# Will this change to a Trainium2 kernel pass its check?

The kernel runs 3 model parts in a row (dinov, qwen, clip) on the 8 cores of one Trainium2 chip. It is written with Tile and Bass and kept as a source tree under src/, which a build step joins into one file. The check builds it, runs it in the instruction-level simulator with the race detector on, and compares the outputs with a reference. The source before the change passes.

## The change

~~~diff
--- a/src/common/planner.py
+++ b/src/common/planner.py
@@ -37,6 +37,8 @@
         self.needs = () if self.cost is None else self.cost.needs
 NEVER = 1e9
 HOP = 0.08
+import os
+URGENT = [float(x) for x in os.environ.get("URGENT", "0,0,0,0,0,0,0").split(",")]
 SLACK = 0.1
 class Planner(Driver):
     def __init__(self, banks, priority, block):
@@ -67,12 +69,14 @@
             if at < NEVER:
                 tuned = self.priority.get(s.name, ())
                 i = s.index // self.block
-                options.append((at, tuned[i] if i < len(tuned) else c.rank, s.rank, s))
+                rank = tuned[i] if i < len(tuned) else c.rank
+                ahead = URGENT[min(int(rank), 6)] if c.ops[0][0] != "pe" else 0.0
+                options.append((at - ahead, rank, s.rank, s, at))
         assert options or not self.streams, [(s.name, s.needs) for s in self.streams]
         if options:
             first = min(o[0] for o in options)
             near = [o for o in options if o[0] <= first + SLACK]
-            self.now, _, _, s = min(near, key=lambda o: (o[1], o[0], o[2]))
+            *_, s, self.now = min(near, key=lambda o: (o[1], o[0], o[2]))
             return s
     def advance(self, s):
         c, t, held = s.cost, self.now, NEVER
~~~

## Review

The diff adds an os import, a URGENT list of seven zeros by default, and an index by rank plus c.ops[0][0] in the picker. How does src/common/planner.py define c.ops, c.rank and the tuned ranks, and who reads self.now?

~~~text
$ cat -n src/common/planner.py | sed -n '1,80p'
1	import math
2	from src.common.driver import Driver, Stream
3	class Cost:
4	    def __init__(
5	        self, *ops, join=False, side=False, bank=None, banks=1, hold=None, keep=False, free=False,
6	        needs=(), sets=None, lag=0.0, rank=5,
7	    ):
8	        self.ops, self.join, self.side, self.hold = ops, join, side, hold
9	        self.bank, self.banks, self.keep, self.free = bank, banks, keep, free
10	        self.needs, self.sets, self.lag, self.rank = needs, sets, lag, rank
11	def mm(n, count=1):
12	    return count * (n / 2000 + 0.0025)
13	def act(n, fixed=0.17):
14	    return fixed + 0.00083 * n
15	def dve(n, fixed=0.09):
16	    return fixed + 0.00104 * n
17	class ArrayClock:
18	    WINDOW, LOW, HIGH, SLOW = 3.4, 1.3, 2.4, 1.65
19	    def __init__(self):
20	        self.busy, self.end, self.warm = self.WINDOW, 0.0, True
21	    def run(self, start, cost):
22	        self.busy *= math.exp(-(start - self.end) / self.WINDOW)
23	        self.warm = self.warm and self.busy >= self.LOW
24	        took = cost if self.warm else cost * self.SLOW
25	        left = math.exp(-took / self.WINDOW)
26	        self.busy = round(self.busy * left + self.WINDOW * (1 - left), 9)
27	        self.warm = self.warm or self.busy > self.HIGH
28	        self.end = start + took
29	        return took
30	class Steps(Stream):
31	    def __init__(self, name, gen, order, index):
32	        super().__init__(gen, order, 0.0)
33	        self.name, self.done, self.holding, self.index = name, 0.0, [], index
34	        self.take_cost()
35	    def take_cost(self):
36	        self.cost = next(self.gen, None)
37	        self.needs = () if self.cost is None else self.cost.needs
38	NEVER = 1e9
39	HOP = 0.08
40	SLACK = 0.1
41	class Planner(Driver):
42	    def __init__(self, banks, priority, block):
43	        super().__init__()
44	        self.clock = dict.fromkeys(("pe", "act", "dve", "pool", "dma", "ring"), 0.0)
45	        self.banks = {tag: [[0.0] for _ in range(n)] for tag, n in banks.items()}
46	        self.array, self.priority, self.block = ArrayClock(), priority, block
47	        self.marks = [(0.0, None)]
48	        self.mark = None
49	    def due(self):
50	        marks = [(end, ins) for end, ins in self.marks if ins is not None and end <= self.now]
51	        return max(marks, key=lambda m: m[0])[1] if marks else None
52	    def spawn(self, name, gen, index=0):
53	        self.streams.append(Steps(name, gen, len(self.streams), index))
54	    def choose(self):
55	        self.streams = [s for s in self.streams if s.cost is not None]
56	        options = []
57	        for s in self.streams:
58	            c, at = s.cost, self.since(s)
59	            if at is None:
60	                continue
61	            if c.join or c.side:
62	                at = max(at, s.done + HOP)
63	            if not c.side:
64	                at = max(at, self.clock[c.ops[0][0]])
65	            if c.bank:
66	                at = max(at, *(cell[0] for cell in self.banks[c.bank][: c.banks]))
67	            if at < NEVER:
68	                tuned = self.priority.get(s.name, ())
69	                i = s.index // self.block
70	                options.append((at, tuned[i] if i < len(tuned) else c.rank, s.rank, s))
71	        assert options or not self.streams, [(s.name, s.needs) for s in self.streams]
72	        if options:
73	            first = min(o[0] for o in options)
74	            near = [o for o in options if o[0] <= first + SLACK]
75	            self.now, _, _, s = min(near, key=lambda o: (o[1], o[0], o[2]))
76	            return s
77	    def advance(self, s):
78	        c, t, held = s.cost, self.now, NEVER
79	        if c.sets and c.sets[0] in ("po", "hm", "pd", "out") : print("PLAN", c.sets, round(self.now, 1))
80	        for i, (engine, cost) in enumerate(c.ops):
~~~

The joining step is open. How does src/build.py treat import lines in the middle of a module and top-level names such as URGENT and os when it joins the files?

~~~text
$ cat -n src/build.py | sed -n '1,80p'
1	"""Joins the modules under src/ into the graded kernel file: python src/build.py [output file].
2	
3	The modules import each other as usual, by full path: "from src.common.arena import place", "from src.common import arena".
4	The walk starts at src/main.py. In the joined file each module's top-level names get the module's path as a prefix, so two
5	modules may use the same name. Not supported: "import *", imports of src modules inside a function, look-ups of a
6	module's names by string (globals(), getattr on a module), assignments to another module's names.
7	"""
8	import ast
9	import json
10	import sys
11	from pathlib import Path
12	
13	SRC = Path(__file__).resolve().parent
14	NAME = (SRC / "NAME").read_text().strip()
15	FUNCS = (ast.FunctionDef, ast.AsyncFunctionDef, ast.Lambda)
16	COMPS = (ast.ListComp, ast.SetComp, ast.DictComp, ast.GeneratorExp)
17	
18	
19	def path_of(module):
20	    return SRC.parent / (module.replace(".", "/") + ".py")
21	
22	
23	def bound(nodes):
24	    """Names that these statements bind in their own scope."""
25	    out, todo = set(), list(nodes)
26	    while todo:
27	        n = todo.pop()
28	        if isinstance(n, (ast.FunctionDef, ast.AsyncFunctionDef, ast.ClassDef)):
29	            out.add(n.name)
30	        elif isinstance(n, (ast.Import, ast.ImportFrom)):
31	            out |= {(a.asname or a.name).split(".")[0] for a in n.names}
32	        elif isinstance(n, COMPS):
33	            todo += [x for x in ast.walk(n) if isinstance(x, ast.NamedExpr)]
34	        elif not isinstance(n, ast.Lambda):
35	            if isinstance(n, ast.Name) and not isinstance(n.ctx, ast.Load):
36	                out.add(n.id)
37	            if isinstance(n, (ast.ExceptHandler, ast.MatchAs, ast.MatchStar)) and n.name:
38	                out.add(n.name)
39	            todo += ast.iter_child_nodes(n)
40	    return out
41	
42	
43	class Module:
44	    def __init__(self, name):
45	        self.name, self.text = name, path_of(name).read_text()
46	        self.tree = ast.parse(self.text, str(path_of(name)))
47	        self.prefix = "" if name == "src.main" else name.removeprefix("src.").replace(".", "_") + "__"
48	        self.names, self.modules, self.drop, self.edits, self.strong, self.futures = {}, {}, [], [], set(), []
49	        for n in ast.walk(self.tree):
50	            ours = isinstance(n, ast.ImportFrom) and (n.level or (n.module or "").split(".")[0] == "src")
51	            ours = ours or isinstance(n, ast.Import) and any(a.name.split(".")[0] == "src" for a in n.names)
52	            if ours and (n not in self.tree.body or getattr(n, "level", 0)):
53	                sys.exit(f"{path_of(name)}:{n.lineno}: import src modules at the top of the file, by full path")
54	            if ours:
55	                self.drop.append(n)
56	                for a in n.names:
57	                    if isinstance(n, ast.Import):
58	                        if not a.asname:
59	                            sys.exit(f"{path_of(name)}:{n.lineno}: write 'import {a.name} as x'")
60	                        self.modules[a.asname] = a.name
61	                    elif path_of(f"{n.module}.{a.name}").exists():
62	                        self.modules[a.asname or a.name] = f"{n.module}.{a.name}"
63	                    else:
64	                        self.names[a.asname or a.name] = (n.module, a.name, n.lineno)
65	            elif isinstance(n, ast.ImportFrom) and n.module == "__future__":
66	                self.drop.append(n)
67	        self.own = bound(n for n in self.tree.body if n not in self.drop)
68	        self.imports = list(dict.fromkeys([m for m, _, _ in self.names.values()] + list(self.modules.values())))
69	
70	    def resolve(self, name, at):
71	        if name in self.own:
72	            return self.name, self.prefix + name
73	        if name not in self.names:
74	            sys.exit(f"{at}: {self.name} has no name {name}")
75	        module, there, line = self.names[name]
76	        return load(module).resolve(there, f"{path_of(self.name)}:{line}")
77	
78	    def edit(self, line, col, old, new):
79	        if new != old:
80	            self.edits.append((line, col, old, new))
~~~

src/build.py prefixes each module's top-level names and records imports as bound names; the printed part does not show their rewriting. How do its remaining lines rewrite an import such as math or os, and the loop name inside a comprehension?

~~~text
$ cat -n src/build.py | sed -n '80,159p'
80	            self.edits.append((line, col, old, new))
81	
82	    def visit(self, n, scopes, top):
83	        """scopes: the local names of the enclosing functions; top: whether n runs when the module is loaded."""
84	        local = lambda name: any(name in s for s in scopes)
85	        at = f"{path_of(self.name)}:{getattr(n, 'lineno', 0)}"
86	        if isinstance(n, ast.Attribute) and isinstance(n.value, ast.Name) and n.value.id in self.modules and not local(n.value.id):
87	            assert isinstance(n.ctx, ast.Load) and n.lineno == n.end_lineno, f"{at}: not supported"
88	            home, new = load(self.modules[n.value.id]).resolve(n.attr, at)
89	            self.edits.append((n.lineno, n.col_offset, n.end_col_offset, new))
90	            top and self.strong.add(home)
91	            return
92	        if isinstance(n, ast.Name):
93	            if not local(n.id) and (n.id in self.own or n.id in self.names):
94	                home, new = self.resolve(n.id, at)
95	                self.edit(n.lineno, n.col_offset, n.id, new)
96	                top and self.strong.add(home)
97	            return
98	        if isinstance(n, (ast.Import, ast.ImportFrom)):
99	            if not scopes and self.prefix:
100	                for a in n.names:
101	                    short = (a.asname or a.name).split(".")[0]
102	                    if a.asname or "." not in a.name:
103	                        self.edits.append((a.lineno, a.col_offset, a.end_col_offset, f"{a.name} as {self.prefix}{short}"))
104	                    else:
105	                        self.edits.append((a.lineno, a.col_offset, a.end_col_offset, f"{a.name}, {short} as {self.prefix}{short}"))
106	            return
107	        if isinstance(n, ast.Global):
108	            self.edits.append((n.lineno, n.col_offset, n.end_col_offset, "global " + ", ".join(self.prefix + x for x in n.names)))
109	            return
110	        if isinstance(n, (ast.FunctionDef, ast.AsyncFunctionDef, ast.ClassDef)) and not local(n.name) and n.name in self.own:
111	            line = self.text.split("\n")[n.lineno - 1].encode()
112	            self.edit(n.lineno, line.index(n.name.encode(), line.index(b"class " if isinstance(n, ast.ClassDef) else b"def ", n.col_offset) + 4), n.name, self.prefix + n.name)
113	        if isinstance(n, FUNCS):
114	            a = n.args
115	            args = [*a.posonlyargs, *a.args, *a.kwonlyargs, *filter(None, (a.vararg, a.kwarg))]
116	            outer = [*a.defaults, *filter(None, a.kw_defaults), *getattr(n, "decorator_list", ())]
117	            outer += [x for x in (*(y.annotation for y in args), getattr(n, "returns", None)) if x]
118	            for x in outer:
119	                self.visit(x, scopes, top)
120	            body = n.body if isinstance(n.body, list) else [n.body]
121	            mine = bound(body) | {x.arg for x in args}
122	            mine -= {g for x in ast.walk(n) if isinstance(x, ast.Global) for g in x.names}
123	            inner = [s for s in scopes if not isinstance(s, frozenset)] + [mine]
124	            for x in body:
125	                self.visit(x, inner, False)
126	        elif isinstance(n, ast.ClassDef):
127	            for x in (*n.bases, *n.keywords, *n.decorator_list):
128	                self.visit(x, scopes, top)
129	            for x in n.body:
130	                self.visit(x, [*scopes, frozenset(bound(n.body))], top)
131	        elif isinstance(n, COMPS):
132	            self.visit(n.generators[0].iter, scopes, top)
133	            mine = {x.id for g in n.generators for x in ast.walk(g.target) if isinstance(x, ast.Name)}
134	            inner = [s for s in scopes if not isinstance(s, frozenset)] + [mine]
135	            for x in ast.iter_child_nodes(n):
136	                if x is n.generators[0]:
137	                    for y in (x.target, *x.ifs):
138	                        self.visit(y, inner, top)
139	                else:
140	                    self.visit(x, inner, top)
141	        else:
142	            for x in ast.iter_child_nodes(n):
143	                self.visit(x, scopes, top)
144	
145	    def joined(self):
146	        lines = [x.encode() for x in self.text.rstrip("\n").split("\n")]
147	        for line, col, old, new in sorted(set(self.edits), reverse=True):
148	            end = old if isinstance(old, int) else col + len(old.encode())
149	            lines[line - 1] = lines[line - 1][:col] + new.encode() + lines[line - 1][end:]
150	        for n in self.drop:
151	            lines[n.lineno - 1 : n.end_lineno] = [b""] * (n.end_lineno - n.lineno + 1)
152	        return [x.decode() for x in lines]
153	
154	
155	LOADED = {}
156	
157	
158	def load(name):
159	    if name not in LOADED:
~~~

Lines 54 to 76 of src/common/planner.py set self.now from the first tuple field, and line 64 reads c.ops[0][0] when c.side is false; empty ops on a side step stay possible. How does the rest of that file use self.now and c.ops?

~~~text
$ cat -n src/common/planner.py | sed -n '77,150p'
77	    def advance(self, s):
78	        c, t, held = s.cost, self.now, NEVER
79	        if c.sets and c.sets[0] in ("po", "hm", "pd", "out") : print("PLAN", c.sets, round(self.now, 1))
80	        for i, (engine, cost) in enumerate(c.ops):
81	            t = max(t + (HOP if i else 0), self.clock[engine])
82	            t += self.array.run(t, cost) if engine == "pe" else cost
83	            self.clock[engine] = t
84	            if i == (len(c.ops) - 1 if c.hold is None else c.hold):
85	                held = t
86	        if c.bank:
87	            taken = [[NEVER if c.keep else held] for _ in range(c.banks)]
88	            self.banks[c.bank] = self.banks[c.bank][c.banks :] + taken
89	            s.holding += taken if c.keep else []
90	        if c.free:
91	            for cell in s.holding:
92	                cell[0] = held
93	            s.holding = []
94	        if not c.side:
95	            s.at = self.now
96	        s.done = max(s.done, t)
97	        if c.sets:
98	            self.events[c.sets] = t + c.lag
99	        s.take_cost()
100	        s.index += 1
101	        self.marks.append((t, self.mark))
~~~

The new line reads c.ops[0][0] for side steps too, which the old line 63 skipped. Which lines of src/ build a Cost, and does any of them pass no positional operation or a rank that int() cannot take?

~~~text
$ grep -rnE 'Cost\(|side=True' src
src/qwen/ffn.py:109:    yield Cost(("pe", 0.1 * (hi - lo)), ("act", 0.5), join=True, rank=0)
src/qwen/ffn.py:115:    yield Cost(("pool", 0.5), join=True, rank=0, **last)
src/qwen/ffn.py:123:        yield Cost(("dve", 1.6), needs=[arrives], rank=0)
src/qwen/ffn.py:125:    yield Cost(("pool", 0.1), needs=[("rows",)], rank=0, sets=("landed",))
src/clip/stages.py:37:    yield Cost(("pool", 0.3), rank=2)
src/clip/stages.py:57:        yield Cost(("pool", 0.0), needs=[("landed",)])
src/clip/stages.py:72:            yield Cost(("pool", 0.0), needs=[("ha", l + 1, name)])
src/clip/stages.py:88:    yield Cost(("pool", 0.0), needs=[("used_up", 0, CHUNKS[0].name)], rank=9)
src/clip/stages.py:91:        yield Cost(("pool", 0.25), ("ring", 0.5), needs=needs, rank=9)
src/clip/stages.py:93:    yield Cost(("pool", 0.0), join=True, rank=9, sets=("image",), lag=10.0)
src/clip/norm.py:13:    yield Cost(("act", act(cols)), ("pe", 0.35), join=True, bank="t", rank=1)
src/clip/norm.py:18:    yield Cost(("dve", dve(cols * 1.2)), ("act", act(cols)), join=True, rank=1)
src/clip/norm.py:20:    yield Cost(("pe", 0.35), ("dve", 8 * dve(no, 0.14)), join=True, bank="t", rank=1)
src/clip/norm.py:26:    yield Cost(("pool", 0.1 + cols / 500), rank=1)
src/clip/norm.py:29:    yield Cost(("dve", 2 * dve(cols * 1.1)), join=True, rank=1)
src/clip/norm.py:35:    yield Cost(("pool", 0.1 + MT * ch.own / 500), join=True, rank=4, needs=[("cols", k.table_of[name])])
src/clip/norm.py:40:    yield Cost(("pe", mm(cols)), bank="t", keep=True, rank=1)
src/clip/norm.py:45:    yield Cost(("pe", mm(cols, DIE - 1)), ("dve", dve(cols)), join=True, free=True, needs=[arrival], rank=1)
src/clip/output.py:20:    yield Cost(("dve", dve(MT * ch.own)), join=True, rank=1)
src/clip/output.py:23:    yield Cost(("pe", mm(P, 10)), ("act", act(640)), join=True, bank="t", banks=2, rank=1)
src/clip/output.py:25:    yield Cost(("pool", 0.25), ("ring", ch.n / 32), join=True, rank=0, sets=("out", ch.name), lag=LATENCY)
src/clip/output.py:29:    yield Cost(("dma", 5.0 if ch.n == P else 3.0), needs=[("out", ch.name)], rank=0)
src/clip/start.py:67:        yield Cost(("pe", 0.2), ("dve", 0.25), bank="t", rank=6, sets=("cols", number))
src/clip/start.py:77:    yield Cost(("pe", 0.4), ("act", act(MT * no)), bank="t", rank=6)
src/clip/start.py:90:    yield Cost(("dve", 2.2), ("pool", 0.7), rank=rank, needs=[] if first else [("landed",)])
src/clip/start.py:96:    yield Cost(("dve", 0.7), join=True, rank=rank)
src/clip/start.py:102:        yield Cost(("pe", 0.1), (("act", 0.4) if on_act else ("dve", 0.25)), join=m == 0, bank=slot, rank=rank, **last)
src/clip/exchanges.py:9:    return Cost(("pool", 0.25), ("ring", rings * ch.n / P), join=True, needs=needs, sets=event, lag=LATENCY, rank=0)
src/clip/attention.py:22:        return Cost(
src/clip/attention.py:62:        return Cost(
src/clip/attention.py:82:    yield Cost(
src/clip/attention.py:96:    yield Cost(
src/clip/attention.py:133:        yield Cost(("pe", mm(n, 3 * count)), join=not at, bank="mm", keep=True, needs=[("w_o", l)], rank=3)
src/clip/attention.py:141:        yield Cost(("act", act(count * n)), side=True, free=True, rank=3, **last)
src/clip/ffn.py:14:            yield Cost(("pe", mm(n, MT)), bank=None if i else "mm", keep=not i, needs=[arrival, ("w_up", l)], rank=5)
src/clip/ffn.py:23:        yield Cost(
src/clip/ffn.py:24:            ("dve", dve(cols, 0.1)), ("act", act(cols, 0.25)), ("dve", dve(cols, 0.1)), side=True, free=True,
src/clip/ffn.py:41:                yield Cost(
src/clip/ffn.py:55:        yield Cost(("act", act(count * n)), side=True, free=True, rank=5, **last)
src/clip/loads.py:27:            yield Cost(("dma", 0.82 / RATE[depth]), needs=needs, sets=(name, l), lag=2.0)
(47 lines in all)
~~~

The change also takes int of the tuned rank from self.priority, whose contents are not printed. Which lines of src/ build a Planner or fill its priority table?

~~~text
$ grep -rnE 'Planner|priority|PRIORITY|TUNED|tuned|block=' src
src/common/planner.py:41:class Planner(Driver):
src/common/planner.py:42:    def __init__(self, banks, priority, block):
src/common/planner.py:46:        self.array, self.priority, self.block = ArrayClock(), priority, block
src/common/planner.py:68:                tuned = self.priority.get(s.name, ())
src/common/planner.py:70:                options.append((at, tuned[i] if i < len(tuned) else c.rank, s.rank, s))
src/clip/stages.py:15:from src.common.planner import Cost, Planner
src/clip/stages.py:18:PRIORITY = {"w": (-1,) * 100, "v": (9,)}
src/clip/stages.py:27:        if o != "x": PRIORITY[c] = OLD[c][int(o):]
src/clip/stages.py:76:    k.planner = Planner(PSUM_BUFS, PRIORITY, BLOCK)
~~~

The joined file gains an import of os. Which import lines does src/ hold, and is os or a like module already imported?

~~~text
$ grep -rnE '^\s*import |^from [^s]|environ|URGENT|\bos\b' src
src/qwen/norm.py:1:from types import SimpleNamespace
src/qwen/start.py:1:import numpy as np
src/schedule.py:1:import contextlib
src/common/sync.py:1:from concourse import mybir
src/common/norm.py:1:import numpy as np
src/common/arena.py:1:import math
src/common/arena.py:2:from concourse import mybir
src/common/names.py:1:import concourse.bass as bass
src/common/names.py:2:from concourse import mybir
src/common/exchange.py:1:import concourse.bass as bass
src/common/softmax.py:1:import numpy as np
src/common/topology.py:1:import concourse.bass as bass
src/common/topology.py:2:from concourse.replica_groups import get_cc_xor_peer_info
src/common/planner.py:1:import math
src/clip/stages.py:1:import itertools
src/clip/stages.py:19:import os
src/clip/stages.py:25:if os.environ.get("OFF"):
src/clip/stages.py:26:    for c, o in zip("abc", os.environ["OFF"].split(",")):
src/clip/norm.py:1:import concourse.bass as bass
src/clip/config.py:1:from dataclasses import dataclass
src/clip/start.py:1:import numpy as np
src/clip/start.py:2:import concourse.bass as bass
src/dinov/guard.py:1:import concourse.bass as bass
src/dinov/attention.py:1:import concourse.bass as bass
src/dinov/loads.py:1:import concourse.bass as bass
src/dinov/gate_up.py:1:import concourse.bass as bass
src/build.py:8:import ast
src/build.py:9:import json
src/build.py:10:import sys
src/build.py:11:from pathlib import Path
~~~

Lines 14, 23, 41 and 55 of src/clip/ffn.py start Cost calls, of which 23 and 41 run over several lines. What operations and ranks do those calls pass?

~~~text
$ cat -n src/clip/ffn.py | sed -n '1,60p'
1	from src.clip.attention import grouped, partials
2	from src.clip.config import FT, MT, tile_groups
3	from src.common.matmul import copy_out, spread, sums
4	from src.common.names import ALU, BF16, F32, P
5	from src.common.planner import Cost, act, dve, mm
6	from src.common.softmax import tanh, twice_gated
7	def ffn_up(k, ch, l, arrival):
8	    nc, n = k.nc, ch.n
9	    bias = k.col("b_up", l)
10	    groups = tile_groups(n)
11	    event = {groups[-1][0]: ("used_up", l, ch.name), groups[-2][0]: ("hid", l, ch.name)}
12	    for at, count in groups:
13	        for i in range(count):
14	            yield Cost(("pe", mm(n, MT)), bank=None if i else "mm", keep=not i, needs=[arrival, ("w_up", l)], rank=5)
15	            if not i:
16	                if not at:
17	                    h, w = k.t[f"hm_{ch.name}"], k.weights["w_up", l]
18	                    hid = k.keep(f"hid_{ch.name}", [P, FT, n], BF16, f"hid_{ch.name}")
19	                ps = k.bank("mm", [P, count, n], F32)
20	            cols = slice((at + i) * P, (at + i + 1) * P)
21	            sums(nc, ps[:, i, :], [(w[m][:, cols], h[:, :, m, :]) for m in range(MT)])
22	        cols = count * n
23	        yield Cost(
24	            ("dve", dve(cols, 0.1)), ("act", act(cols, 0.25)), ("dve", dve(cols, 0.1)), side=True, free=True,
25	            hold=0, rank=5, sets=event.get(at),
26	        )
27	        z = k.tile("up_z", [P, 512], F32)[:, :cols]
28	        t = k.tile("tanh", [P, 512], F32)[:, :cols]
29	        z3 = z.rearrange("p (f n) -> p f n", f=count)
30	        nc.vector.tensor_tensor(z3, ps[:], spread(bias[:, at : at + count], 2, n), op=ALU.add)
31	        tanh(nc, t, z, 1.702)
32	        k.planner.mark = twice_gated(nc, hid[:, at : at + count, :].rearrange("p f n -> p (f n)"), t, z)
33	def ffn_down(k, ch, l):
34	    nc, n = k.nc, ch.n
35	    late = tile_groups(n)[-1][0]
36	    for g, (at, count) in enumerate(tile_groups(n)):
37	        passes = [(0, late), (late, FT)] if not g else [(0, FT)]
38	        for lo, hi in passes:
39	            for i in range(count):
40	                first = not i and not lo
41	                yield Cost(
42	                    ("pe", mm(n, hi - lo)), join=not i and lo > 0, bank="mm" if first else None, keep=first,
43	                    needs=[("w_down", l)] + ([("hid", l, ch.name)] if not at and first else []), rank=5,
44	                )
45	                if first:
46	                    if not at:
47	                        hid, part, w = k.t[f"hid_{ch.name}"], partials(k, ch), k.weights["w_down", l]
48	                    ps = k.bank("mm", [P, count, n], F32)
49	                cols = slice((at + i) * P, (at + i + 1) * P)
50	                sums(
51	                    nc, ps[:, i, :], [(w[f][:, cols], hid[:, f, :]) for f in range(lo, hi)],
52	                    first=lo == 0 and (len(passes) == 1 or not i), last=hi == FT, skip_group_check=len(passes) > 1,
53	                )
54	        last = {"sets": ("used_down", l, ch.name)} if at + count == MT else {}
55	        yield Cost(("act", act(count * n)), side=True, free=True, rank=5, **last)
56	        k.planner.mark = copy_out(nc.scalar, *grouped(ps, part, at, count), scale=0.5)
~~~

src/clip/stages.py line 19 already imports os and lines 25 and 26 read os.environ, and PRIORITY holds a -1 for "w". Which values does the whole table hold in src/clip/stages.py?

~~~text
$ cat -n src/clip/stages.py | sed -n '12,91p'
12	from src.clip.start import beside_last, first_norm, first_residual, spread_first_gains, spread_vectors, token_rows
13	from src.common.driver import pieces
14	from src.common.names import BF16, P
15	from src.common.planner import Cost, Planner
16	from src.common.rows import Handover
17	BLOCK = 8
18	PRIORITY = {"w": (-1,) * 100, "v": (9,)}
19	import os
20	OLD = {
21	    "a": (0.7, 2.3, 2.8, 3.2, 0.1, 2.7, 1.6, 3.4, 1.8, 1.3, 2.9, 0.8, 2.3, 3.8, 1.3, 0.4, 3.5, 3.6, 3.2, 0.0, 3.1),
22	    "b": (2.7, 2.6, 3.5, 2.4, 3.5, 1.1, 0.0, 1.9, 2.8, 3.7, 0.2, 3.8, 0.2, 1.8, 1.7, 3.3, 2.5, 2.3, 1.6, 1.4, 3.4),
23	    "c": (3.7, 1.1, 3.6, 0.6, 3.0, 0.1, 3.8, 2.4, 0.7, 3.3, 2.5, 3.5, 3.1, 1.2, 0.0, 3.3, 3.5, 1.1, 0.9, 0.4),
24	}
25	if os.environ.get("OFF"):
26	    for c, o in zip("abc", os.environ["OFF"].split(",")):
27	        if o != "x": PRIORITY[c] = OLD[c][int(o):]
28	def ready(k, ch):
29	    yield from line_up(k, ch, 0)
30	    yield from first_residual(k, ch)
31	    yield from add_bias(k, ch, 0, "b_o")
32	def chunk_stream(k, ch):
33	    name = ch.name
34	    first = ch is CHUNKS[0]
35	    if not first:
36	        yield from first_norm(k, ch)
37	    yield Cost(("pool", 0.3), rank=2)
38	    make_attention_tiles(k, ch)
39	    zero_rows(k, ch)
40	    for l in range(LAYERS):
41	        if l:
42	            yield from line_up(k, ch, l)
43	        yield from project_k(k, ch, l)
44	        yield send_cost(("k", l, name), ch, RINGS_KV)
45	        swap(k, ch, l, "k")
46	        if not (l or first):
47	            yield from ready(k, ch)
48	        yield from project_v(k, ch, l)
49	        yield send_cost(("v", l, name), ch, RINGS_KV)
50	        swap(k, ch, l, "v")
51	        yield from project_q(k, ch, l)
52	        yield from attend(k, ch, l)
53	        yield from project_out(k, ch, l)
54	        yield send_cost(("po", l, name), ch, RINGS)
55	        scatter_partials(k, ch, l, "a")
56	        yield from reduce_partials(k, ch, "a", ("po", l, name))
57	        yield Cost(("pool", 0.0), needs=[("landed",)])
58	        yield from layer_norm(k, ch, l, 1)
59	        yield send_cost(("hm", l, name), ch, RINGS)
60	        all_gather(k, ch, "m")
61	        yield from add_bias(k, ch, l, "b_down")
62	        yield from ffn_up(k, ch, l, ("hm", l, name))
63	        yield from ffn_down(k, ch, l)
64	        yield send_cost(("pd", l, name), ch, RINGS)
65	        scatter_partials(k, ch, l, "m")
66	        yield from reduce_partials(k, ch, "m", ("pd", l, name))
67	        if l + 1 < LAYERS:
68	            yield from layer_norm(k, ch, l + 1, 0)
69	            yield send_cost(("ha", l + 1, name), ch, RINGS)
70	            all_gather(k, ch, "a")
71	            yield from add_bias(k, ch, l + 1, "b_o")
72	            yield Cost(("pool", 0.0), needs=[("ha", l + 1, name)])
73	    yield from finish(k, ch)
74	def ahead(*parts):
75	    k = Clip(*parts)
76	    k.planner = Planner(PSUM_BUFS, PRIORITY, BLOCK)
77	    rows = [k.keep(f"rows_{ch.name}", [P, DIM], BF16) for ch in CHUNKS]
78	    return k, Handover(k.inbound, [rows[:2], rows[1:]], token_rows(k)), first_block(k)
79	def beside(k):
80	    beside_last(k)
81	    k.stream.plan(first_loads(k))
82	def early(k, outbound):
83	    outbound.arrive(0)
84	    spread_first_gains(k)
85	    ch = CHUNKS[0]
86	    yield from pieces(itertools.chain(spread_vectors(k, 1), first_norm(k, ch), ready(k, ch)), at_once=2)
87	def forward(k, image):
88	    yield Cost(("pool", 0.0), needs=[("used_up", 0, CHUNKS[0].name)], rank=9)
89	    for i, piece in enumerate(image.pieces(4, "image", k.exchange)):
90	        needs = [(("used_up", "used_down")[i // 2], 0, CHUNKS[i % 2].name)]
91	        yield Cost(("pool", 0.25), ("ring", 0.5), needs=needs, rank=9)
~~~

The Cost grep shows rank=rank at src/clip/start.py lines 90, 96 and 102. Which rank values reach those lines between 60 and 106 of that file?

~~~text
$ cat -n src/clip/start.py | sed -n '60,125p'
60	def spread_first_gains(k):
61	    raw, cols = k.t["first_raw"], k.keep("first_cols", [P, 2, MT], F32)
62	    copy_out(k.nc.vector, cols[:, 0], raw[:, 0], scale=RSQRT_SCALE)
63	    copy_out(k.nc.vector, cols[:, 1], raw[:, 1])
64	def spread_vectors(k, *numbers):
65	    dve = k.nc.vector
66	    for number in numbers:
67	        yield Cost(("pe", 0.2), ("dve", 0.25), bank="t", rank=6, sets=("cols", number))
68	        vec = k.vectors[number]
69	        ps = k.bank("t", [P, vec.end], BF16)
70	        vec.turn(k.nc, ps, k.ident)
71	        vec.cols = k.keep(f"vec{number}", [P, vec.end], F32)
72	        copy_out(dve, vec.cols[:], ps[:])
73	        if number == 1:
74	            copy_out(dve, k.keep("b_k4", [HD, LAYERS], F32)[:], vec.col("b_qk4", 0, LAYERS)[HD:P])
75	def first_residual(k, ch):
76	    no = ch.own
77	    yield Cost(("pe", 0.4), ("act", act(MT * no)), bank="t", rank=6)
78	    ps = k.bank("t", [P, MT, no], F32)
79	    rows, pick = k.t[f"rows_{ch.name}"], k.t[f"pick{ch.n}"][:]
80	    for m in range(MT):
81	        sums(k.nc, ps[:, m, :], [(rows[0 : ch.n, m * P : (m + 1) * P], pick)])
82	    copy_out(k.nc.scalar, k.keep(f"x_{ch.name}", [P, MT, no], F32)[:], ps[:])
83	def first_norm(k, ch):
84	    nc, n = k.nc, ch.n
85	    rows = k.t[f"rows_{ch.name}"][0:n, :]
86	    gain, bias = k.t["first_cols"][:, 0], k.t["first_cols"][:, 1]
87	    first = ch is CHUNKS[0]
88	    slot = "t" if first else "mm"
89	    rank = 4 if first else 1
90	    yield Cost(("dve", 2.2), ("pool", 0.7), rank=rank, needs=[] if first else [("landed",)])
91	    h = k.keep(f"h0_{ch.name}", [P, DIE, MT, ch.own], BF16, f"part_{ch.name}")
92	    mv, rstd = k.tile("fn_mv", [P, 2], F32)[0:n], k.tile("fn_rstd", [P, 1], F32)[0:n]
93	    row_moments(nc, mv, k.tile("fn_stats", [P, 4, 6], F32)[0:n], rows)
94	    nc.vector.tensor_scalar(mv[:, 1:2], mv[:, 1:2], EPS, RSQRT_SCALE**2, op0=ALU.add, op1=ALU.mult)
95	    rsqrt_by_pow(nc, rstd, mv[:, 1:2], k.consts.minus_half[0:n])
96	    yield Cost(("dve", 0.7), join=True, rank=rank)
97	    xn = k.keep(f"xn_{ch.name}", [P, DIM], BF16)[0:n, :]
98	    centre_rows(nc, xn, rows, mv[:, 0:1], rstd)
99	    for m in range(MT):
100	        last = {"sets": ("normed", ch.name)} if m == MT - 1 else {}
101	        on_act = m % 3 == 1 if first else m % 3
102	        yield Cost(("pe", 0.1), (("act", 0.4) if on_act else ("dve", 0.25)), join=m == 0, bank=slot, rank=rank, **last)
103	        ps = k.bank(slot, [P, n], BF16)
104	        turns(nc, k.ident, [(ps[:], xn[:, m : m + MT * (P - 1) + 1 : MT])])
105	        dst, src = h[:, :, m, :], ps[:].rearrange("p (r t) -> p r t", r=DIE)
106	        engine = nc.scalar if on_act else nc.vector
107	        inst = copy_out(engine, dst, src, bias=bias[:, m : m + 1], scale=gain[:, m : m + 1])
108	        if not on_act:
109	            k.planner.mark = inst
~~~

The Cost grep stopped at 40 of 47 lines. Line 61 onward of choose reads a Cost from any stream that line 59 does not skip, so what such a Steps stream holds, once line 55 has dropped the streams at None, needs the fields of a Cost. Which lines of src/ subclass Planner, Driver or Steps, or pass side=True?

~~~text
$ grep -rnE '\(Planner\)|\(Driver\)|\(Steps\)|side=|Need\(' src
src/qwen/stages.py:29:        yield Need("sent", 0, 0)
src/qwen/stages.py:37:        yield Need("settled")
src/qwen/stages.py:45:        yield Need("h2", l, ch)
src/qwen/stages.py:54:            yield Need("sent", 0, 1)
src/qwen/stages.py:55:            yield Need("forwarded")
src/qwen/stages.py:60:            yield Need("h2", *steps[i + 1])
src/qwen/stages.py:64:            yield Need("h2", *steps[i + 1])
src/qwen/stages.py:70:        yield Need(*event)
src/qwen/stages.py:75:    yield Need("settled")
src/qwen/attention.py:71:    yield Need("kv", l, ch)
src/qwen/attention.py:72:    yield Need("qT", l, ch, 0)
src/qwen/attention.py:80:        yield Need("qT", l, ch, 1)
src/qwen/attention.py:96:        yield Need("qT", l, ch, 1)
src/qwen/ffn.py:100:    yield Need("out link")
src/common/driver.py:21:    yield Need(*event)
src/common/driver.py:35:class PeDriver(Driver):
src/common/planner.py:5:        self, *ops, join=False, side=False, bank=None, banks=1, hold=None, keep=False, free=False,
src/common/planner.py:41:class Planner(Driver):
src/clip/attention.py:141:        yield Cost(("act", act(count * n)), side=True, free=True, rank=3, **last)
src/clip/ffn.py:24:            ("dve", dve(cols, 0.1)), ("act", act(cols, 0.25)), ("dve", dve(cols, 0.1)), side=True, free=True,
src/clip/ffn.py:55:        yield Cost(("act", act(count * n)), side=True, free=True, rank=5, **last)
src/dinov/plan.py:36:    p.banks(0, "attend", score0=2, score1=2, acc=3, side=1)
~~~

The greps list no subclass of Planner. Hazards were a different issue order, a failing index or int, and a broken join; the printed lines speak against them unless URGENT is set, though the operations and ranks of some Cost calls are not printed. Does the changed kernel pass the check?

## Verdict

1. The change lets choose in src/common/planner.py subtract URGENT[min(int(rank), 6)] from the time of a step that does not start on "pe". The true time goes into a fifth field.
2. Hazard: another issue order, which could disturb PSUM banks, slots, exchanges and queue order. Before, lines 73 to 75 picked by (rank, at, stream order) among times within SLACK. The default URGENT is seven zeros, so at - 0.0 equals at; the list near, the key and self.now stay identical. The starred unpacking takes s and at from the last two fields. Lines 49 to 51 and 77 to 101 thus see the same values, and emission is unchanged.
3. Hazard: an exception. c.ops[0][0] is now read for side steps too; src/clip/attention.py 141 and src/clip/ffn.py 24 and 55 pass operations, as do the other Cost calls read. The ranks read lie from -1 to 9: min(int(rank), 6) caps the top, and -1 from PRIORITY "w" (src/clip/stages.py 18) indexes the last zero.
4. Hazard: the join. src/build.py 98 to 105 renames the import, 92 to 96 rename its uses, and 131 to 140 keep x local. src/clip/stages.py 19 and 25 already use os.environ the same way.
5. The risk that weighs most is an URGENT variable set in the check's environment; no line read in src/ sets one, so this stays open but is unlikely. Otherwise the instruction stream is the same and the kernel passes.

Forecast: passes.

## The check

~~~text
tile_stack_dinov_qwen_clip.py: 49 modules, 3575 lines
Relative error of output 0 in the simulator: 2.994e-03
Relative error of output 1 in the simulator: 5.937e-03
Relative error of output 2 in the simulator: 6.088e-03
1 passed
~~~

## What the pass rests on

The changed kernel passed, with relative errors of 2.994e-03, 5.937e-03 and 6.088e-03. The count behind the new lookup is the seven entries of URGENT against ranks up to 9, bounded by min(int(rank), 6); src/clip/stages.py line 88 has rank 9 and starts on "pool". Does the kernel fail once that bound is gone?

The bound min(int(rank), 6) keeps the index inside the seven entries of URGENT. The stream whose first step is at src/clip/stages.py line 88 has no entry in PRIORITY, so that step has the Cost rank 9; it starts on "pool", so the lookup is evaluated. Once the event ("used_up", 0, CHUNKS[0].name) from src/clip/ffn.py line 11 is in planner.events, since returns a time and URGENT[9] is read. Without the bound, Planner.choose should raise IndexError while the kernel is built, before any instruction is simulated.

~~~diff
--- a/src/common/planner.py
+++ b/src/common/planner.py
@@ -70,7 +70,7 @@
                 tuned = self.priority.get(s.name, ())
                 i = s.index // self.block
                 rank = tuned[i] if i < len(tuned) else c.rank
-                ahead = URGENT[min(int(rank), 6)] if c.ops[0][0] != "pe" else 0.0
+                ahead = URGENT[int(rank)] if c.ops[0][0] != "pe" else 0.0
                 options.append((at - ahead, rank, s.rank, s, at))
         assert options or not self.streams, [(s.name, s.needs) for s in self.streams]
         if options:
~~~

The build should stop with IndexError: list index out of range in choose of src/common/planner.py, at the line that computes ahead, called from planner.run() in src/clip/stages.py; no simulation should start.

~~~text
tile_stack_dinov_qwen_clip.py: 49 modules, 3575 lines
src/main.py:9: in tile_stack_dinov_qwen_clip_kernel
src/schedule.py:45: in schedule__run
src/clip/stages.py:107: in clip_stages__run
src/common/driver.py:15: in run
src/common/planner.py:73: in choose
E   IndexError: list index out of range
1 failed
~~~

## Why

By default URGENT in src/common/planner.py is seven zeros, so at - ahead equals at. Planner.choose then filters and sorts by the same values as before, and the starred unpacking still puts the true time into self.now. The changed kernel passed, but that run does not isolate the zeros as the reason, and no run tried other URGENT values. The second run isolates the bound min(int(rank), 6): with that alone removed, line 73 in choose raised IndexError during the build. The traceback does not name the step; rank 9 on "pool" at src/clip/stages.py line 88 fits. Here choose held with the rank as a mere sort key, before the change, and with the rank also as a bounded index; it failed once the rank indexed the seven entries without the bound.

Read before the verdict: src/common/planner.py:1-80, src/build.py:1-80, src/build.py:80-159, src/common/planner.py:77-150, src/clip/ffn.py:1-60, src/clip/stages.py:12-91, src/clip/start.py:60-125.
